# Will this change to a Trainium2 kernel pass its check?

The kernel runs 3 model parts in a row (internlm, longf, tinymoe) on the 8 cores of one Trainium2 chip. It is written with Tile and Bass and kept as a source tree under src/, which a build step joins into one file. The check builds it, runs it in the instruction-level simulator with the race detector on, and compares the outputs with a reference. The source before the change passes.

## The change

~~~diff
--- a/src/longf/near.py
+++ b/src/longf/near.py
@@ -73,7 +73,7 @@
     rows.gather(link, plan.near_out_rows[:], plan.near_rows[:])
 def keep_rows(k, plan, which):
     source, op, name = ((plan.near_rows, ALU.mult, "g_m"), (plan.own_out, ALU.add, "b_m"))[which]
-    spread = half_tiles(k, "spread", NEAR_OWN)
+    spread = [k.sums.take("spread", [NEAR_OWN, HALF], F32) for _ in range(2)]
     wide_chain(k, spread, [(k.consts.row(ROW_NORMS + NORMS.index(name), ROWS, NEAR_OWN), plan.rows[:])], True, True)
     for half, bank in zip(HALVES, spread):
         k.nc.vector.tensor_tensor(plan.own_out[:, half], source[:, half], bank[:], op)
--- a/src/score.py
+++ b/src/score.py
@@ -80,16 +80,16 @@
     near_attend(0), mix(4), near_attend(1), near(0), warm(2), near_attend(2), near_attend(3),
     flip_rows(), weigh2(0), mark(2), load_small(), load_lift(0, 1, after=2), load_lift(1, after=2), near_out(4),
     near(1), far_out(3), near(2), far_out(2), near(3), near(4), near(5), near(6),
-    weigh2(1), merge_gains(), flip2(3), project2(3),
-    near(7), near(8), mark_sent(3), load_lower(0, after=3), load_lift(2), flip_heads2(3), far_out(4), far_out(0), near_out(0), load_own(),
+    weigh2(1), far_out(4), merge_gains(), far_out(0),
+    near(7), near_out(0), near(8), mark_sent(3), flip2(3), project2(3), load_lower(0, after=3), load_lift(2), flip_heads2(3), load_own(),
 )
 TINYMOE = (
     flip3(), keep3(), far_out(1), links(1), weigh2(2), lift(0, 0), flip_weights2(0), lift(0, 1), mix2(0), flip_weights2(1), weigh2(3),
     lift(0, 2), mix2(1), flip_weights2(2), lift(0, 3), mix2(2), flip_weights2(3), lift(1, 0), mix2(3), own(0), load_lower(1), load_lift(3),
-    load_lower(2), scales(), send_far(), lift(1, 1), lift(1, 2), factors(), gate(0), lift(1, 3), gate(1), near(9),
-    spread_norm(0), spread_norm(1), near(10), lower(0), lift(2, 0), lift(2, 1), own(1), lift(2, 2), lift(2, 3), own(2), mark_sent(6),
-    load_lift(4, after=6), load_lower(3), load_lower(4), gate(2), lower(1), expert(3), own_lift(0), own_lift(1), own_lift(2),
+    load_lower(2), load_lift(4), scales(), send_far(), near(9), lift(1, 1), lift(1, 2), near(10), factors(), gate(0), lift(1, 3), gate(1),
+    spread_norm(0), spread_norm(1), lower(0), lift(2, 0), lift(2, 1), own(1), lift(2, 2), lift(2, 3), own(2), mark_sent(6),
+    load_lower(3, after=6), load_lower(4), gate(2), lower(1), expert(3), own_lift(0), own_lift(1), own_lift(2),
     own_lower(0), own_lower(1), own(3), own_lower(2), own_lower(3), own(4),
-    store_near(1, 2, 3, 4), store_far(), expert(4), lower(4), finish(0), own(5), own(6), finish(1), finish(2),
+    store_near(1, 2, 3, 4), store_far(), expert(4), lower(4), finish(0), own(5), own(6), wake(8), finish(1), finish(2),
 )
 
--- a/src/tinymoe/output.py
+++ b/src/tinymoe/output.py
@@ -19,7 +19,13 @@
     for c, total in enumerate(plan.totals):
         columns = slice(c * BANK_COLUMNS, (c + 1) * BANK_COLUMNS)
         k.nc.tensor.matmul(total[:], lhsT=owners, rhs=plan.parts[:, columns], start=False, stop=True, skip_group_check=True)
-        copy(k.nc, ("act", "dve", "act")[c], mine[:, columns], total[:])
+        if c < len(plan.totals) - 1:
+            copy(k.nc, ("act", "dve")[c], mine[:, columns], total[:])
+            continue
+        half = BANK_COLUMNS // 2
+        for n, engine in enumerate(("act", "dve")):
+            some = slice(n * half, (n + 1) * half)
+            copy(k.nc, engine, mine[:, columns][:, some], total[:, some])
     plan.landed = link.to_first([plan.y_all[:]], [(lambda rank: plan.y_all[rank * OWN : (rank + 1) * OWN, :], mine)])
 def store(k, plan):
     k.nc.sync.dma_start(out=k.outs[2][:, :], in_=plan.y_all[:])
~~~

## Review

The change reorders src/score.py, takes the spread banks from k.sums, and splits the last output copy. What do the steps in src/score.py name?

~~~text
$ cat -n src/score.py | sed -n '1,80p'
1	from typing import NamedTuple
2	class Step(NamedTuple):
3	    name: str
4	    numbers: tuple
5	    after: int | None
6	def step(name):
7	    return lambda *numbers, after=None: Step(name, numbers, after)
8	stats = step("stats")
9	flip = step("flip")
10	spread_gain = step("spread_gain")
11	scale = step("scale")
12	load_w_o = step("load_w_o")
13	project = step("project")
14	turn = step("turn")
15	flip_heads = step("flip_heads")
16	weigh = step("weigh")
17	flip_weights = step("flip_weights")
18	mix = step("mix")
19	begin_weights = step("begin_weights")
20	end_weights = step("end_weights")
21	near_out = step("near_out")
22	far_out = step("far_out")
23	send_far = step("send_far")
24	store_near = step("store_near")
25	store_far = step("store_far")
26	late_consts = step("late_consts")
27	near_consts = step("near_consts")
28	flip2 = step("flip2")
29	project2 = step("project2")
30	flip_heads2 = step("flip_heads2")
31	links = step("links")
32	load_own = step("load_own")
33	weigh2 = step("weigh2")
34	flip_weights2 = step("flip_weights2")
35	mix2 = step("mix2")
36	near_attend = step("near_attend")
37	near = step("near")
38	own = step("own")
39	own_lift = step("own_lift")
40	own_lower = step("own_lower")
41	spread_norm = step("spread_norm")
42	mark = step("mark")
43	mark_sent = step("mark_sent")
44	hold_sends = step("hold_sends")
45	wake = step("wake")
46	warm = step("warm")
47	load_heads = step("load_heads")
48	load_biases = step("load_biases")
49	load_rows = step("load_rows")
50	load_small = step("load_small")
51	flip_rows = step("flip_rows")
52	scales = step("scales")
53	merge_gains = step("merge_gains")
54	keep3 = step("keep3")
55	flip3 = step("flip3")
56	factors = step("factors")
57	lift = step("lift")
58	gate = step("gate")
59	lower = step("lower")
60	expert = step("expert")
61	finish = step("finish")
62	load_lift = step("load_lift")
63	load_lower = step("load_lower")
64	INTERNLM = (
65	    spread_gain(), wake(20), scale(0), flip(0), stats(0), load_biases(), load_rows(),
66	    project(0, 0), project(0, 1), scale(1), flip(1), stats(1), scale(2), project(0, 2), project(0, 3), turn(0), load_w_o(), stats(2),
67	    load_heads(), project(1, 0), project(1, 1), flip(2), project(1, 2), scale(3), flip_heads(0), weigh(0), project(1, 3),
68	    turn(1), stats(3),
69	    project(2, 0), project(2, 1), flip_heads(1), flip_weights(0), flip(3), weigh(1), mix(0), project(2, 2), scale(4),
70	    project(2, 3), turn(2), stats(4), late_consts(),
71	    project(3, 0), flip_heads(2), flip_weights(1), project(3, 1), mix(1), weigh(2), flip(4), project(3, 2), project(3, 3),
72	    turn(3), flip_weights(2), project(4, 0), flip_heads(3), mix(2), weigh(3), project(4, 1), project(4, 2), project(4, 3),
73	    flip_weights(3), turn(4), mix(3), near_out(1), flip_heads(4), begin_weights(4), near_out(2), end_weights(4), near_out(3),
74	)
75	CROSSING = (
76	    links(0), near_consts(), flip2(0), project2(0), flip2(1), flip_heads2(0), project2(1), flip2(2), mark(1),
77	    load_lift(0, 0, after=1), flip_heads2(1), project2(2), flip_weights(4), flip_heads2(2),
78	)
79	LONGF = (
80	    near_attend(0), mix(4), near_attend(1), near(0), warm(2), near_attend(2), near_attend(3),
~~~

The change itself uses k.sums.take with the name spread. Where in src/ are k.sums and half_tiles defined and used?

~~~text
$ grep -rnE 'sums|half_tiles|spread' src
src/tinymoe/tokens.py:32:    total = k.sums.take("squares", [TOKENS, 1], F32)
src/tinymoe/tokens.py:43:    root = k.sums.take("root", [P, TOKENS], F32)
src/tinymoe/tokens.py:46:    factor = k.sums.take("factor", [P, EXPERTS, TOKENS], F32)
src/tinymoe/experts.py:11:def lift(k, plan, x, quarter, sums):
src/tinymoe/experts.py:14:        sums += lift_banks(k, 1)
src/tinymoe/experts.py:15:    lift_matrix(k, plan, (plan.gate, plan.up)[which][x], sums[which], (2 * half, 2 * half + 1))
src/tinymoe/experts.py:16:def gate(k, plan, x, sums):
src/tinymoe/experts.py:20:    nc.vector.tensor_tensor(gated[:], sums[0][:], plan.root[:].unsqueeze(1).to_broadcast(wide), ALU.mult)
src/tinymoe/experts.py:22:    nc.vector.tensor_tensor(lifted[:], sums[1][:], plan.factor[:, x, :].unsqueeze(1).to_broadcast(wide), ALU.mult)
src/tinymoe/experts.py:25:def lower(k, plan, x, hidden, sums):
src/tinymoe/experts.py:26:    for c, bank in enumerate(sums):
src/tinymoe/output.py:5:def partial(k, plan, sums):
src/tinymoe/output.py:6:    for c, bank in enumerate(sums):
src/tinymoe/pipeline.py:10:    def step(self, k, plan, x, before, sums):
src/tinymoe/pipeline.py:19:            (self.lowered, 1): [plan.down[x - 1], before, *sums, plan.hT],
src/tinymoe/pipeline.py:24:            lower(k, plan, x - 1, before, sums).then_inc(self.lowered, 1)
src/score.py:10:spread_gain = step("spread_gain")
src/score.py:41:spread_norm = step("spread_norm")
src/score.py:65:    spread_gain(), wake(20), scale(0), flip(0), stats(0), load_biases(), load_rows(),
src/score.py:90:    spread_norm(0), spread_norm(1), near(10), lower(0), lift(2, 0), lift(2, 1), own(1), lift(2, 2), lift(2, 3), own(2), mark_sent(6),
src/schedule.py:56:            "spread_gain": lambda: tokens1.spread_gain(k, p),
src/schedule.py:91:            lambda: near.norm_sums(k, self.link, p),
src/schedule.py:119:            "spread_norm": lambda n: own.spread_norm(k, p, n),
src/schedule.py:139:        sums, hidden = {}, {}
src/schedule.py:142:                experts3.lift(k, p, x, quarter, sums.setdefault(x, []))
src/schedule.py:144:            hidden[x] = experts3.gate(k, p, x, sums[x])
src/schedule.py:147:            hidden[x] = pipeline.step(k, p, x, hidden[x - 1], self.sums)
src/schedule.py:150:                self.sums = experts3.output_banks(k)
src/schedule.py:151:            experts3.lower(k, p, x, hidden[x], self.sums)
src/schedule.py:153:            lambda: (output3.partial(k, p, self.sums), output3.scatter(self.link, p), output3.residual(k, p, self.two.own_out)),
src/internlm/tokens.py:12:def spread_gain(k, plan):
src/internlm/tokens.py:15:        columns, bank = slice(n * size, (n + 1) * size), k.spread.take("gain", [P, size], F32)
src/internlm/attention.py:37:    out = (k.sums if i == TILES - 1 else k.mixes).take("mix", [HEAD, QUERIES, P], F32)
src/common/consts.py:23:        self.spread_owners(self.owned[:, PAD : PAD + ROWS])
src/common/consts.py:33:    def spread_owners(self, out):
src/common/program.py:14:        self.spread = Banks(self.arena, [2, 3, 4, 5])
src/common/program.py:24:        self.sums = Banks(self.arena, [6, 7])
src/longf/near.py:19:    k.consts.spread_owners(plan.near_owners[:])
src/longf/near.py:20:def half_tiles(k, name, count=NEAR):
src/longf/near.py:26:    out = plan.near_out = half_tiles(k, "near_out")
(57 lines in all)
~~~

k.sums is Banks over banks 6 and 7 at src/common/program.py line 24, built on self.arena. How does src/common/arena.py place a tile on a bank?

~~~text
$ cat -n src/common/arena.py | sed -n '1,80p'
1	from math import prod
2	from src.common.types import BYTES
3	SLOT = 36_864
4	A, B, C, D = (n * SLOT for n in range(4))
5	SMALL = 4 * SLOT
6	END = 212_800
7	BANK = 2048
8	PHASES = ("load", "attn1", "proj1", "attn2", "crit2", "ffn2", "moe", "moe2", "out")
9	def size_of(shape, dtype):
10	    return -(-prod(shape[1:]) * BYTES[dtype] // 32) * 32
11	class Arena:
12	    def __init__(self, tc, stack):
13	        self.pool = stack.enter_context(tc.sbuf_pool(name="arena", bufs=1))
14	        self.banks = stack.enter_context(tc.psum_pool(name="banks", bufs=1))
15	        self.spots = []
16	        self.count = 0
17	    def fresh(self, name):
18	        self.count += 1
19	        return f"{name}_{self.count}"
20	    def claim(self, name, at, size, life):
21	        first, last = (PHASES.index(x) for x in (life.split("-") * 2)[:2])
22	        assert at % 32 == 0 and at + size <= END, (name, at, size)
23	        for other, lo, hi, since, until in self.spots:
24	            clash = at < hi and lo < at + size and first <= until and since <= last
25	            assert not clash, f"{name} and {other} share bytes"
26	        self.spots.append((name, at, at + size, first, last))
27	    def put(self, name, shape, dtype, at):
28	        label = self.fresh(name)
29	        return self.pool.tile(list(shape), dtype, name=label, tag=label, offset=at)
30	    def sbuf(self, name, shape, dtype, at, life):
31	        self.claim(name, at, size_of(shape, dtype), life)
32	        return self.put(name, shape, dtype, at)
33	    def psum(self, name, shape, dtype, bank):
34	        assert bank + -(-prod(shape[1:]) * BYTES[dtype] // BANK) <= 8, name
35	        label = self.fresh(name)
36	        return self.banks.tile(list(shape), dtype, name=label, tag=label, offset=bank * BANK)
37	class Area:
38	    def __init__(self, arena, start, end):
39	        self.arena, self.at, self.end = arena, start, end
40	    def _room(self, name, shape, dtype, count=1):
41	        at = self.at
42	        self.at += size_of(shape, dtype) * count
43	        assert self.at <= self.end, f"{name} ends at {self.at}, past {self.end}"
44	        return at
45	    def take(self, name, shape, dtype, life):
46	        return self.arena.sbuf(name, shape, dtype, self._room(name, shape, dtype), life)
47	    def ring(self, name, shape, dtype, count, life):
48	        return Ring(self.arena, name, shape, dtype, self._room(name, shape, dtype, count), count, life)
49	class Banks:
50	    def __init__(self, arena, banks, width=1):
51	        self.arena, self.places, self.turn = arena, banks[::width], 0
52	    def take(self, name, shape, dtype):
53	        bank = self.places[self.turn % len(self.places)]
54	        self.turn += 1
55	        return self.arena.psum(name, shape, dtype, bank)
56	class Ring:
57	    def __init__(self, arena, name, shape, dtype, at, count, life):
58	        self.arena, self.name, self.shape, self.dtype, self.at, self.count, self.turn = arena, name, list(shape), dtype, at, count, 0
59	        self.size = size_of(shape, dtype)
60	        arena.claim(name, at, self.size * count, life)
61	    def take(self):
62	        at = self.at + self.size * (self.turn % self.count)
63	        self.turn += 1
64	        return self.arena.put(self.name, self.shape, self.dtype, at)
~~~

src/common/arena.py answered it in part: Banks.take cycles through its list by a turn counter and each psum tile gets a fresh tag (lines 33 to 36), so ordering of overlaps rests on Tile itself. What does the second half of src/schedule.py hold for near and wake?

~~~text
$ cat -n src/schedule.py | sed -n '81,160p'
81	        tile = attention2.tile_group
82	        near_steps = (
83	            lambda: near.begin_projection(k, p, self.one),
84	            lambda: near.end_projection(k, p),
85	            lambda: near.norm_mid(k, p),
86	            lambda: near.flip_mid(k, p),
87	            lambda: near.lift(k, p),
88	            lambda: near.begin_lower(k, p),
89	            lambda: near.lower(k, self.link, p),
90	            lambda: near.sum_parts(k, p),
91	            lambda: near.norm_sums(k, self.link, p),
92	            lambda: near.keep_rows(k, p, 0),
93	            lambda: near.keep_rows(k, p, 1),
94	        )
95	        near_attention = (
96	            lambda: attention2.score_heads(k, p, group),
97	            lambda: attention2.soften(k, p, group),
98	            lambda: attention2.flip_weights(k, p, group),
99	            lambda: (attention2.mix_values(k, p, group, p.near_mix[:]), attention2.gather_near(self.link, p)),
100	        )
101	        own_steps = (
102	            lambda: attention2.scatter_own(self.link, p),
103	            lambda: own.project(k, p),
104	            lambda: own.gather_mid(k, self.link, p),
105	            lambda: own.scatter_parts(self.link, p, 0),
106	            lambda: own.scatter_parts(self.link, p, 1),
107	            lambda: own.finish(k, p),
108	            lambda: own.send(self.link, p),
109	        )
110	        return {
111	            "mark": lambda n: k.marks.pass_by(k.nc.tensor, n),
112	            "mark_sent": lambda n: k.marks.pass_by(k.nc.gpsimd, n),
113	            "hold_sends": lambda n: k.marks.hold_sends(n),
114	            "late_consts": lambda: k.consts.late(),
115	            "wake": lambda n: keep_warm(k.nc, k.flips.take("warm", [P, P], F32)[:], k.consts.ident[:], n),
116	            "warm": lambda n, bank=0: keep_warm(k.nc, k.arena.psum("warm", [P, 512], F32, bank)[:], p.w_o[:, 0, 0:512], 2 * n),
117	            "near_consts": lambda: near.constants(k, p),
118	            "flip_rows": lambda: params2.flip_rows(k, p),
119	            "spread_norm": lambda n: own.spread_norm(k, p, n),
120	            "flip2": lambda j: tokens2.flip_tokens(k, p, self.one, j),
121	            "project2": lambda j: qkv2.project(k, p, j),
122	            "flip_heads2": lambda j: qkv2.flip_heads(k, p, j),
123	            "links": lambda n: (near_links, last_links)[n](),
124	            "load_heads": lambda: self.load(loads2.head_loads(k, p, self.pool_core)),
125	            "load_biases": lambda: self.load(loads2.bias_loads(k, p, self.core)),
126	            "load_rows": lambda: self.load(loads2.row_loads(k, p)),
127	            "load_own": lambda: loads2.load_own_rows(k, p, self.one),
128	            "weigh2": lambda j: attention2.weigh(k, p, tile(j)),
129	            "flip_weights2": lambda j: attention2.flip_weights(k, p, tile(j)),
130	            "mix2": lambda j: attention2.mix_values(k, p, tile(j), attention2.owned(p, j)),
131	            "near_attend": lambda n: near_attention[n](),
132	            "near": lambda n: near_steps[n](),
133	            "own": lambda n: own_steps[n](),
134	            "own_lift": lambda f: own.lift(k, p, f),
135	            "own_lower": lambda j: [own.lower(k, p, j, h) for h in range(2)],
136	        }
137	    def tinymoe(self):
138	        k, p = self.k, self.three
139	        sums, hidden = {}, {}
140	        def lift(x, *quarters):
141	            for quarter in quarters or range(4):
142	                experts3.lift(k, p, x, quarter, sums.setdefault(x, []))
143	        def gate(x):
144	            hidden[x] = experts3.gate(k, p, x, sums[x])
145	        pipeline = Pipeline(k.tc)
146	        def step(x):
147	            hidden[x] = pipeline.step(k, p, x, hidden[x - 1], self.sums)
148	        def lower(x):
149	            if x == 0:
150	                self.sums = experts3.output_banks(k)
151	            experts3.lower(k, p, x, hidden[x], self.sums)
152	        last_steps = (
153	            lambda: (output3.partial(k, p, self.sums), output3.scatter(self.link, p), output3.residual(k, p, self.two.own_out)),
154	            lambda: output3.finish(k, self.link, p, self.two.near_owners[:]),
155	            lambda: self.link.collect(
156	                [self.two.landed, p.landed],
157	                lambda: (own.store_output(k, self.two), output3.store(k, p)),
158	                ENGINE.SP,
159	                ENGINE.Activation,
160	            ),
~~~

src/schedule.py lines 82 to 135 tied near(9) to keep_rows and wake to k.flips. Hazards: banks 6 and 7 shared by spread, wake(8) over a live bank, and the split copy. How does finish map in the rest of src/schedule.py?

~~~text
$ cat -n src/schedule.py | sed -n '160,215p'
160	            ),
161	        )
162	        return {
163	            "load_small": lambda: self.load(loads3.small_loads(k, p)),
164	            "load_lift": lambda x, *which: self.load(loads3.lift_loads(k, p, x, which or (0, 1))),
165	            "load_lower": lambda x: self.load(loads3.lower_loads(k, p, x)),
166	            "merge_gains": lambda: tokens3.merge_gains(k, p, self.two),
167	            "flip3": lambda: tokens3.flip_tokens(k, p, self.two),
168	            "keep3": lambda: tokens3.keep_tokens(k, p, self.two),
169	            "scales": lambda: tokens3.scales(k, p),
170	            "factors": lambda: tokens3.factors(k, p),
171	            "lift": lift,
172	            "gate": gate,
173	            "lower": lower,
174	            "expert": step,
175	            "finish": lambda n: last_steps[n](),
176	        }
177	def run(tc, ins, outs, stack):
178	    with tc.manual_schedule():
179	        s = Schedule(Program(tc, ins, outs, stack))
180	        s.begin()
181	        for steps in (score.INTERNLM, score.CROSSING, score.LONGF, score.TINYMOE):
182	            s.play(steps)
183	        s.links.close()
~~~

The steps are played inside tc.manual_schedule() (src/schedule.py line 178). For banks 6 and 7, when do squares, root and factor in src/tinymoe/tokens.py take and release their k.sums tiles around near(9)?

~~~text
$ cat -n src/tinymoe/tokens.py | sed -n '1,60p'
1	from src.common.norms import scale_and_shift
2	from src.common.pe import chain, flip
3	from src.common.types import ALU, BF16, F32, FN, P
4	from src.longf.config import NORMS, ROW_NORMS
5	from src.longf.params import norm_of, pair_columns
6	from src.tinymoe.config import EPS, EXPERTS, SOURCE_WIDTH, STEPS, TOKENS
7	SOURCE_STEPS = SOURCE_WIDTH // P
8	ORDER = [n + at for n in range(SOURCE_STEPS) for at in range(0, STEPS, SOURCE_STEPS)]
9	def merge_gains(k, plan, before):
10	    for which in range(2):
11	        row = ROW_NORMS + NORMS.index(("g_m", "b_m")[which])
12	        source = before.params[:, SOURCE_STEPS : 2 * SOURCE_STEPS, row]
13	        for at in range(0, STEPS, SOURCE_STEPS):
14	            gain = plan.gain_raw[:].rearrange("p s b -> p (s b)")[:, at : at + SOURCE_STEPS]
15	            k.nc.vector.tensor_tensor(plan.merged[:, which, at : at + SOURCE_STEPS], source, gain, ALU.mult)
16	def flip_tokens(k, plan, before):
17	    plan.banks = []
18	    for b in range(2):
19	        bank = k.flips.take("flip", [P, SOURCE_STEPS // 2, TOKENS], BF16)
20	        flip(k.nc, bank, [before.near_out_rows[:, pair_columns(n)] for n in range(b, SOURCE_STEPS, 2)], k.consts.ident)
21	        plan.banks.append(bank)
22	    for n in ORDER:
23	        gain, bias = (plan.merged[:, which, n : n + 1] for which in range(2))
24	        scale_and_shift(k.nc, ("dve", "act")[n % 2], plan.hT[:, n, :], plan.banks[n % 2][:, n % SOURCE_STEPS // 2, :], gain, bias)
25	def keep_tokens(k, plan, before):
26	    for n in range(SOURCE_STEPS):
27	        gain, bias = norm_of(before, "m", n, pairs=True)
28	        scale_and_shift(k.nc, ("dve", "act")[n % 2], plan.yT[:, n, :], plan.banks[n % 2][:, n // 2, :], gain, bias)
29	def scales(k, plan):
30	    nc = k.nc
31	    nc.scalar.activation(plan.squares[:], plan.yT[:], FN.Square)
32	    total = k.sums.take("squares", [TOKENS, 1], F32)
33	    chain(nc, total[:], [(plan.squares[:, n, :], k.consts.one[:]) for n in range(SOURCE_STEPS)])
34	    nc.vector.tensor_scalar(plan.scale[:], total[:], scalar1=1.0 / SOURCE_WIDTH, scalar2=EPS, op0=ALU.mult, op1=ALU.add)
35	    nc.gpsimd.tensor_tensor(plan.scale[:], plan.scale[:], k.consts.half[:TOKENS, :], ALU.pow)
36	    nc.vector.tensor_copy(plan.high[:], plan.scale[:])
37	    nc.vector.tensor_tensor(plan.low[:], plan.scale[:], plan.high[:], ALU.subtract)
38	    for n, part in enumerate((plan.high, plan.low)):
39	        nc.vector.tensor_scalar_mul(plan.scales[:, n, :], k.consts.ident[:TOKENS, :TOKENS], part[:])
40	def factors(k, plan):
41	    nc = k.nc
42	    both = [plan.scales[:, n, :] for n in range(2)]
43	    root = k.sums.take("root", [P, TOKENS], F32)
44	    chain(nc, root[:], [(k.consts.one[:TOKENS, :].to_broadcast([TOKENS, P]), scale) for scale in both])
45	    nc.vector.tensor_copy(plan.root[:], root[:])
46	    factor = k.sums.take("factor", [P, EXPERTS, TOKENS], F32)
47	    for x in range(EXPERTS):
48	        chain(nc, factor[:, x, :], [(plan.gates[:, x : x + 1].to_broadcast([TOKENS, P]), scale) for scale in both])
49	    nc.vector.tensor_copy(plan.factor[:], factor[:])
~~~

src/tinymoe/tokens.py lines 32 to 49 show that squares, root and factor are each read out by a vector instruction in the step that takes them; in the changed order scales(), with squares, stands before near(9), and factors(), with root and factor, after near(10). For wake(8), where do plan.totals of src/tinymoe/output.py lie and when are they first written?

~~~text
$ cat -n src/tinymoe/output.py | sed -n '1,30p'
1	from src.common import rows
2	from src.common.evac import copy
3	from src.common.types import F32
4	from src.tinymoe.config import BANK_COLUMNS, OWN, SOURCE_WIDTH, WIDTH
5	def partial(k, plan, sums):
6	    for c, bank in enumerate(sums):
7	        copy(k.nc, "act", plan.part[:, c * BANK_COLUMNS : (c + 1) * BANK_COLUMNS], bank[:])
8	def scatter(link, plan):
9	    rows.scatter(link, plan.parts[:], plan.part[:])
10	def residual(k, plan, rows):
11	    plan.totals = [k.arena.psum("total3", [OWN, BANK_COLUMNS], F32, bank) for bank in (1, 6, 7)]
12	    for at in range(0, WIDTH, BANK_COLUMNS // 2):
13	        c, n = divmod(at, BANK_COLUMNS)
14	        source = rows[:, at % SOURCE_WIDTH : at % SOURCE_WIDTH + BANK_COLUMNS // 2]
15	        out = plan.totals[c][:, n : n + BANK_COLUMNS // 2]
16	        k.nc.tensor.matmul(out, lhsT=k.consts.ident[0:OWN, 0:OWN], rhs=source, start=n == 0, stop=False, skip_group_check=True)
17	def finish(k, link, plan, owners):
18	    mine = plan.y_all[0:OWN, :]
19	    for c, total in enumerate(plan.totals):
20	        columns = slice(c * BANK_COLUMNS, (c + 1) * BANK_COLUMNS)
21	        k.nc.tensor.matmul(total[:], lhsT=owners, rhs=plan.parts[:, columns], start=False, stop=True, skip_group_check=True)
22	        copy(k.nc, ("act", "dve", "act")[c], mine[:, columns], total[:])
23	    plan.landed = link.to_first([plan.y_all[:]], [(lambda rank: plan.y_all[rank * OWN : (rank + 1) * OWN, :], mine)])
24	def store(k, plan):
25	    k.nc.sync.dma_start(out=k.outs[2][:, :], in_=plan.y_all[:])
~~~

src/tinymoe/output.py line 11 puts the totals in banks 1, 6 and 7 from finish(0) on, and finish(1) still reads them, while wake(8) stands between and takes from k.flips. Which lines of src/ take from k.flips, so that the turn at wake(8) can be counted?

~~~text
$ grep -rnE 'flips|^TILES|^STEPS|^PAIRS|^HEADS|^HIDDEN_STEPS|^QUERIES|for .* in .*GROUP' src
src/tinymoe/tokens.py:19:        bank = k.flips.take("flip", [P, SOURCE_STEPS // 2, TOKENS], BF16)
src/tinymoe/config.py:6:STEPS = WIDTH // 128
src/tinymoe/config.py:7:HIDDEN_STEPS = HIDDEN // 128
src/schedule.py:115:            "wake": lambda n: keep_warm(k.nc, k.flips.take("warm", [P, P], F32)[:], k.consts.ident[:], n),
src/internlm/tokens.py:31:        bank = k.flips.take("flip", [P, HALF, P], BF16)
src/internlm/config.py:3:TILES = TOKENS // 128
src/internlm/config.py:7:QUERIES = 2
src/internlm/config.py:8:STEPS = WIDTH // 128
src/internlm/qkv.py:34:    bank = k.flips.take("flip", [P, TURNED, P], BF16)
src/common/consts.py:4:TILES = 4
src/common/program.py:13:        self.flips = Banks(self.arena, [0, 1])
src/longf/params.py:8:    bank = k.flips.take("flip", [P, BLOCKS, 8], BF16)
src/longf/tokens.py:9:    bank = k.flips.take("flip", [P, STEPS, P], BF16)
src/longf/config.py:3:TILES = TOKENS // 128
src/longf/config.py:5:HEADS = 2
src/longf/config.py:7:STEPS = WIDTH // 128
src/longf/config.py:10:HIDDEN_STEPS = HIDDEN // 8 // 128
src/longf/near.py:41:        bank = k.flips.take("flip", [P, STEPS // 2, NEAR], BF16)
src/longf/attention.py:44:        bank = k.flips.take("flip", [P, len(group.keys), group.count], BF16)
src/longf/qkv.py:12:    bank = k.flips.take("flip", [P, 2, P], BF16)
~~~

k.flips lies over banks 0 and 1 (src/common/program.py line 13). The grep listed k.flips takes in tinymoe/tokens.py, schedule.py, internlm/tokens.py, internlm/qkv.py, and longf/params.py, tokens.py, near.py, attention.py and qkv.py, nine in all. In src/internlm, which function and loop hold the take at tokens.py line 31?

~~~text
$ grep -rnE '^ *(def|for|if|return|while) |flips|HALF|TURNED' src/internlm
src/internlm/tokens.py:7:HALF = STEPS // 2
src/internlm/tokens.py:8:def near_columns(core):
src/internlm/tokens.py:9:    return bass.ds(core * NEAR_COLUMNS, NEAR_COLUMNS)
src/internlm/tokens.py:10:def far_columns(core):
src/internlm/tokens.py:11:    return bass.ds(core * FAR_COLUMNS + READ, FAR_COLUMNS)
src/internlm/tokens.py:12:def spread_gain(k, plan):
src/internlm/tokens.py:14:    for n in range(4):
src/internlm/tokens.py:18:def scale_tokens(k, plan, i):
src/internlm/tokens.py:21:def statistics(k, plan, i, core):
src/internlm/tokens.py:27:def flip_tokens(k, plan, i):
src/internlm/tokens.py:30:    for half, engine in enumerate(("dve", "act")):
src/internlm/tokens.py:31:        bank = k.flips.take("flip", [P, HALF, P], BF16)
src/internlm/tokens.py:32:        flip(k.nc, bank, [blocks[:, half * HALF + s, :] for s in range(HALF)], k.consts.ident)
src/internlm/tokens.py:33:        copy(k.nc, engine, xT[:, half * HALF : (half + 1) * HALF, :], bank[:])
src/internlm/config.py:9:TURNED = QUERIES + 1
src/internlm/output.py:6:def project_columns(k, banks, plan, i, w, x):
src/internlm/output.py:10:    return out
src/internlm/output.py:11:def own_far(plan, i):
src/internlm/output.py:12:    return plan.y_far[:, i * FAR_COLUMNS : (i + 1) * FAR_COLUMNS]
src/internlm/output.py:13:def own_first(plan):
src/internlm/output.py:14:    return plan.y_far[:, TILES * FAR_COLUMNS :]
src/internlm/output.py:15:def project_near(k, link, plan, i):
src/internlm/output.py:17:    if i == 0:
src/internlm/output.py:23:def project_far(k, plan, i):
src/internlm/output.py:26:def send_far(link, plan):
src/internlm/output.py:28:def store_near(k, plan, tiles):
src/internlm/output.py:29:    def store():
src/internlm/output.py:30:        for i in tiles:
src/internlm/output.py:34:def store_far(k, link, plan):
src/internlm/output.py:36:    def others(rows, first, width):
src/internlm/output.py:37:        return rows[:, first + width : first + CORES * width].rearrange("t (r c) -> t r c", c=width)
src/internlm/output.py:38:    def store():
src/internlm/output.py:42:        for i in range(TILES):
src/internlm/plan.py:4:from src.internlm.config import ANGLE_PARTS, CHUNKS, FAR_COLUMNS, HEAD, NEAR_COLUMNS, PACK, QUERIES, STEPS, TILES, TURNED, WEIGHTS, WIDTH
src/internlm/plan.py:6:    def __init__(self, k):
src/internlm/plan.py:11:        for c in range(CHUNKS):
src/internlm/plan.py:13:            for name, width in WEIGHTS:
src/internlm/plan.py:40:        self.raw = s.ring("raw", [P, TURNED, HEAD], BF16, 1, "attn1")
src/internlm/plan.py:41:        self.qk = s.ring("qk", [P, TURNED, HEAD], BF16, 1, "attn1")
src/internlm/plan.py:42:        self.part = s.ring("part", [P, 2, TURNED, HEAD], BF16, 1, "attn1")
(74 lines in all)
~~~

src/internlm/tokens.py lines 30 and 31 take twice in each flip, so flip(0) to flip(4) take ten; the qkv.py lines are not among those printed. In src/longf, which functions and loops hold the takes in params.py, tokens.py, attention.py and qkv.py?

~~~text
$ grep -rnE 'def (flip\w*|tile_group|near_group)|flips\.take|^    for |^class |^        for b|^HEADS' src/longf
src/longf/params.py:7:def flip_rows(k, plan):
src/longf/params.py:8:    bank = k.flips.take("flip", [P, BLOCKS, 8], BF16)
src/longf/params.py:10:    for n, columns in enumerate(blocks):
src/longf/tokens.py:7:def flip_tokens(k, plan, before, j):
src/longf/tokens.py:9:    bank = k.flips.take("flip", [P, STEPS, P], BF16)
src/longf/config.py:5:HEADS = 2
src/longf/near.py:13:    for n, pick in enumerate(plan.picks):
src/longf/near.py:23:    for h in halves:
src/longf/near.py:39:def flip_mid(k, plan):
src/longf/near.py:40:    for h, engine in enumerate(("act", "dve")):
src/longf/near.py:41:        bank = k.flips.take("flip", [P, STEPS // 2, NEAR], BF16)
src/longf/near.py:51:    for f in range(HIDDEN_STEPS):
src/longf/near.py:58:    for s in range(STEPS):
src/longf/near.py:64:    for h, engine in enumerate(("act", "dve")):
src/longf/near.py:78:    for half, bank in zip(HALVES, spread):
src/longf/plan.py:5:class Plan:
src/longf/own.py:28:    for n, (lhsT, w) in enumerate(pairs):
src/longf/own.py:36:    for s in range(STEPS):
src/longf/own.py:43:    for h in range(2):
src/longf/own.py:65:    for h in range(2):
src/longf/own.py:67:        for b in range(BLOCKS):
src/longf/own.py:75:    for out, op, n in ((plan.wide[:], ALU.mult, 0), (rows_of(plan, 0), ALU.add, 1)):
src/longf/own.py:81:    for h, queue in enumerate((k.nc.scalar, k.nc.sync)):
src/longf/attention.py:8:class Group:
src/longf/attention.py:12:def near_group():
src/longf/attention.py:14:def tile_group(j):
src/longf/attention.py:28:    for last, (at, mask) in enumerate(adds, 1):
src/longf/attention.py:41:def flip_weights(k, plan, group):
src/longf/attention.py:43:    for h, engine in enumerate(("dve", "act")):
src/longf/attention.py:44:        bank = k.flips.take("flip", [P, len(group.keys), group.count], BF16)
src/longf/attention.py:52:    for h in range(HEADS):
src/longf/loads.py:12:    for n, name in enumerate("qkv"):
src/longf/loads.py:18:    for n, name in enumerate("qkv"):
src/longf/loads.py:21:    for row, name in ((ROW_O, "b_o"), (ROW_DOWN, "b_down"), *((ROW_NORMS + n, name) for n, name in enumerate(NORMS))):
src/longf/loads.py:25:    for name in ("w_o", "w_up", "w_down"):
src/longf/loads.py:29:    for rank, _ in arms(k.tc, ENGINE.SP):
src/longf/qkv.py:11:def flip_heads(k, plan, j):
src/longf/qkv.py:12:    bank = k.flips.take("flip", [P, 2, P], BF16)
~~~

src/longf shows one take each in flip_rows, flip_tokens and flip_heads, and two each in flip_mid and flip_weights (near.py lines 40 to 41, attention.py lines 43 to 44). Parity at wake(8) now hangs on src/internlm/qkv.py. Does line 34 take once per step, and in which step?

~~~text
$ cat -n src/internlm/qkv.py | sed -n '10,50p'
10	        at = 0
11	        for tile in plan.w[s // size]:
12	            width = tile.shape[-1]
13	            start, stop = (s, at) == (0, 0), s == STEPS - 1 and at + width == QKV
14	            rhs = tile[:, s % size, :]
15	            k.nc.tensor.matmul(out[:, at : at + width], lhsT=xT[:, s, :], rhs=rhs, start=start, stop=stop, skip_group_check=True)
16	            at += width
17	def turn_heads(k, plan, i):
18	    nc = k.nc
19	    root, qkv = plan.root[:, i : i + 1], plan.projected[i]
20	    raw, part, qk = plan.raw.take(), plan.part.take(), plan.qk.take()
21	    scaled(nc, "act", raw[:].rearrange("t h e -> t (h e)"), qkv[:, 0 : TURNED * HEAD], root)
22	    scaled(nc, "act", plan.v[:, i, :], qkv[:, TURNED * HEAD :], root)
23	    pairs, straight, crossed, out = (t.rearrange("t h (two e) -> t h two e", two=2) for t in (raw[:], part[:, 0], part[:, 1], qk[:]))
24	    cos, sin = plan.angles_of(i)
25	    cos = cos.unsqueeze(1).unsqueeze(1).to_broadcast([P, TURNED, 2, HEAD // 2])
26	    sin = sin.unsqueeze(1).to_broadcast([P, TURNED, HEAD // 2])
27	    nc.vector.tensor_tensor(straight, pairs, cos, ALU.mult)
28	    for half in range(2):
29	        nc.vector.tensor_tensor(crossed[:, :, half, :], pairs[:, :, 1 - half, :], sin, ALU.mult)
30	    for half, op in enumerate((ALU.subtract, ALU.add)):
31	        nc.vector.tensor_tensor(out[:, :, half, :], straight[:, :, half, :], crossed[:, :, half, :], op)
32	    plan.heads[i] = qk
33	def flip_heads(k, plan, i):
34	    bank = k.flips.take("flip", [P, TURNED, P], BF16)
35	    flip(k.nc, bank, [plan.heads[i][:, h, :] for h in range(TURNED)], k.consts.ident)
36	    copy(k.nc, "dve", plan.qkT[:, i], bank[:])
~~~

src/internlm/qkv.py line 34 takes once per flip_heads, so 1 + 10 + 5 + 4 + 4 + 2 + 1 + 2 + 2 + 8 = 39 takes (wake, flip, flip_heads, flip2, flip_heads2, near_attend, flip_rows, flip_mid, flip3, flip_weights2) precede wake(8), giving index 1, bank 1. Does keep_warm write that bank on the PE?

~~~text
$ grep -rnE 'def keep_warm|matmul|transpose|range\(' src/common/pe.py
6:        last = nc.tensor.matmul(out, lhsT=lhsT, rhs=rhs, start=start and n == 0, stop=stop and n == len(pairs) - 1)
10:        nc.tensor.transpose(out[: prod(block.shape[1:]), n, :], block, ident[: block.shape[0], : block.shape[0]])
12:    return [ap[:, at : at + width] for at in range(0, ap.shape[-1], width)]
13:def keep_warm(nc, out, rows, count):
14:    for _ in range(count):
15:        nc.tensor.matmul(out, lhsT=rows[:, 0:P], rhs=rows, start=True, stop=True)
~~~

Yes: keep_warm issues PE matmuls with start=True into the taken bank (src/common/pe.py lines 13 to 15), so wake(8) writes bank 1 while totals[0] is live. The open question is what the check reports for it.

## Verdict

1. The diff takes spread from k.sums, moves near(9), splits a copy, and adds wake(8) between finish(0) and finish(1).
2. Spread: squares, root and factor (tinymoe/tokens.py 32-49) are read out in their own steps. For these three tiles this hazard is closed.
3. The split copy reads disjoint halves after the same matmul (tinymoe/output.py 21). Likely harmless.
4. Weightiest: totals[0] lies in bank 1 (tinymoe/output.py 11), written by PE in finish(0) and used again by PE in finish(1). Before, no k.flips take stood between.
5. Now wake(8) follows 39 takes: wake 1, flip 10, flip_heads 5, flip2 4, flip_heads2 4, near_attend 2, flip_rows 1, flip_mid 2, flip3 2, flip_weights2 8. Index 39 mod 2 is 1, so bank 1 (program.py 13, arena.py 53).
6. keep_warm writes it by PE matmul (pe.py 15), while totals[0] still needs the later PE matmul in finish(1). finish(1) is written after wake(8), and the steps are played inside tc.manual_schedule() (schedule.py 178): the build likely reports a deadlock.

Forecast: deadlock.

## The check

~~~text
tile_stack_internlm_longf_tinymoe.py: 40 modules, 1530 lines
E   concourse.bass_interp.DeadlockException: Deadlock detected!
E   Tile warm_363_4111 (needed by I-4112, InstMatmult from src/common/pe.py:15) is waiting for a slot of tag 'warm_363' (without tag= or offset=, a tile's tag is its name) of pool 'banks' (bufs=1); live tiles on the bytes of that tag's free slots: total3_358_3940.
E   If tiles on the same bytes must be live at the same time, give one of them other bytes, for example with offset= or a larger ring window.
Core 0 deadlocked waiting for tile slot warm_363_4111 (space=PSUM, bytes=262144, tag=Some("warm_363_banks_100")) in I-4112
(cores stuck: [0]; every core's waits and its program are in check.log)
1 failed
~~~

## Finding the cause

The output confirmed the forecast: warm_363 waits at src/common/pe.py line 15 for total3_358 on the same bytes. The warm tile needs a bank apart from 1, 6 and 7. Which banks do the expert output tiles in src/tinymoe/experts.py take, and which lines draw on k.own, k.lone and k.lifts?

~~~text
$ grep -rnE 'k\.(own|lone|lifts|arena\.psum)|def output_banks|arena\.psum' src
src/tinymoe/experts.py:6:    return [k.lifts.take("lift", [P, HIDDEN_STEPS, TOKENS], F32) for _ in range(count)]
src/tinymoe/experts.py:32:def output_banks(k):
src/tinymoe/experts.py:33:    return [k.arena.psum("down3", [TOKENS, BANK_COLUMNS], F32, bank) for bank in (1, 6, 7)][: WIDTH // BANK_COLUMNS]
src/tinymoe/output.py:11:    plan.totals = [k.arena.psum("total3", [OWN, BANK_COLUMNS], F32, bank) for bank in (1, 6, 7)]
src/schedule.py:116:            "warm": lambda n, bank=0: keep_warm(k.nc, k.arena.psum("warm", [P, 512], F32, bank)[:], p.w_o[:, 0, 0:512], 2 * n),
src/common/arena.py:55:        return self.arena.psum(name, shape, dtype, bank)
src/longf/own.py:25:    out = k.lone.take("out2", [P, HALF], F32)
src/longf/own.py:34:    bank = k.lone.take("flip", [P, BLOCKS, P], BF16)
src/longf/own.py:48:    bank = k.own.take("hidden2", [P, TOKENS], F32)
src/longf/own.py:54:    bank = k.own.take("down2", [P, HALF], F32)
src/longf/own.py:64:    bank = k.lone.take("rows", [P, HALF], F32)
~~~

src/tinymoe/experts.py line 33 puts down3 in banks 1, 6 and 7, the lifts lie in banks 2 to 5 (line 6), and the k.lone and k.own takes of longf/own.py lie in 0, 4 and 5. Does src/tinymoe/pipeline.py finish with the lift banks of expert(4) before lower(4) reads the hidden tile?

~~~text
$ cat -n src/tinymoe/pipeline.py | sed -n '1,45p'
1	from src.common.types import ALU, FN, P
2	from src.tinymoe.config import HIDDEN_STEPS, TOKENS
3	from src.tinymoe.experts import lift_banks, lift_matrix, lower
4	WIDE = [P, HIDDEN_STEPS, TOKENS]
5	class Pipeline:
6	    def __init__(self, tc):
7	        self.lifted, self.scaled, self.opened, self.closed, self.lowered = (
8	            tc.alloc_semaphore(f"expert_{name}") for name in ("lifted", "scaled", "opened", "closed", "lowered")
9	        )
10	    def step(self, k, plan, x, before, sums):
11	        nc = k.nc
12	        banks, gated, lifted, hidden = lift_banks(k), plan.gated.take(), plan.lifted.take(), plan.hidden.take()
13	        matrices = (plan.gate[x], plan.up[x])
14	        done = {
15	            (self.lifted, 2): list(matrices),
16	            (self.scaled, 2): [*banks, plan.root, plan.factor],
17	            (self.opened, 1): [],
18	            (self.closed, 1): [gated, lifted, hidden],
19	            (self.lowered, 1): [plan.down[x - 1], before, *sums, plan.hT],
20	        }
21	        with k.tc.tile_critical(name=f"expert_{x}", done=done):
22	            for w, bank in zip(matrices, banks):
23	                lift_matrix(k, plan, w, bank, range(HIDDEN_STEPS)).then_inc(self.lifted, 1)
24	            lower(k, plan, x - 1, before, sums).then_inc(self.lowered, 1)
25	            self._open(nc, plan, x, banks, gated, lifted, hidden)
26	        return hidden
27	    def _open(self, nc, plan, x, banks, gated, lifted, hidden):
28	        root, factor = (t.unsqueeze(1).to_broadcast(WIDE) for t in (plan.root[:], plan.factor[:, x, :]))
29	        nc.vector.wait_ge(self.lifted, 1)
30	        nc.vector.tensor_tensor(gated[:], banks[0][:], root, ALU.mult).then_inc(self.scaled, 1)
31	        nc.scalar.wait_ge(self.scaled, 1)
32	        nc.scalar.activation(gated[:], gated[:], FN.Silu).then_inc(self.opened, 1)
33	        nc.vector.wait_ge(self.lifted, 2)
34	        nc.vector.tensor_tensor(lifted[:], banks[1][:], factor, ALU.mult).then_inc(self.scaled, 1)
35	        nc.vector.wait_ge(self.scaled, 2)
36	        nc.vector.wait_ge(self.opened, 1)
37	        nc.vector.tensor_tensor(hidden[:], gated[:], lifted[:], ALU.mult).then_inc(self.closed, 1)
~~~

Yes: src/tinymoe/pipeline.py lines 30 to 37 read both lift banks before hidden is written, and lower(4) needs hidden. Does the kernel pass once wake can name a bank and wake(8) uses bank 4?

The message says that warm_363, written by the matmul at src/common/pe.py line 15, waits for a slot whose bytes hold total3_358. That is wake(8), which the change put between finish(0) and finish(1) in src/score.py. It takes from k.flips over banks 0 and 1 (src/common/program.py line 13); 39 takes precede it, so Banks.take gives bank 1. The residual in finish(0) has written totals[0] to bank 1 (src/tinymoe/output.py line 11), and the last use of that tile follows a PE matmul in finish(1), which the written order puts behind wake(8). The warm matmul waits for its own successor on PE. Bank 4 was last used by own_lower or the lifts, both read out before finish(0).

~~~diff
--- a/src/schedule.py
+++ b/src/schedule.py
@@ -112,7 +112,12 @@
             "mark_sent": lambda n: k.marks.pass_by(k.nc.gpsimd, n),
             "hold_sends": lambda n: k.marks.hold_sends(n),
             "late_consts": lambda: k.consts.late(),
-            "wake": lambda n: keep_warm(k.nc, k.flips.take("warm", [P, P], F32)[:], k.consts.ident[:], n),
+            "wake": lambda n, bank=None: keep_warm(
+                k.nc,
+                (k.flips.take("warm", [P, P], F32) if bank is None else k.arena.psum("warm", [P, P], F32, bank))[:],
+                k.consts.ident[:],
+                n,
+            ),
             "warm": lambda n, bank=0: keep_warm(k.nc, k.arena.psum("warm", [P, 512], F32, bank)[:], p.w_o[:, 0, 0:512], 2 * n),
             "near_consts": lambda: near.constants(k, p),
             "flip_rows": lambda: params2.flip_rows(k, p),
--- a/src/score.py
+++ b/src/score.py
@@ -90,6 +90,6 @@
     spread_norm(0), spread_norm(1), lower(0), lift(2, 0), lift(2, 1), own(1), lift(2, 2), lift(2, 3), own(2), mark_sent(6),
     load_lower(3, after=6), load_lower(4), gate(2), lower(1), expert(3), own_lift(0), own_lift(1), own_lift(2),
     own_lower(0), own_lower(1), own(3), own_lower(2), own_lower(3), own(4),
-    store_near(1, 2, 3, 4), store_far(), expert(4), lower(4), finish(0), own(5), own(6), wake(8), finish(1), finish(2),
+    store_near(1, 2, 3, 4), store_far(), expert(4), lower(4), finish(0), own(5), own(6), wake(8, 4), finish(1), finish(2),
 )
 
~~~

The build should no longer stop at the warm tile, since bank 4 has no live tile there and wake(20) keeps its turn in k.flips. The check likely passes.

~~~text
tile_stack_internlm_longf_tinymoe.py: 40 modules, 1535 lines
Relative error of output 0 in the simulator: 3.708e-03
Relative error of output 1 in the simulator: 6.815e-03
Relative error of output 2 in the simulator: 7.846e-03
1 passed
~~~

The fix was run again with one part left out at a time (lines of the changed kernel):
- src/schedule.py:115: needed; without it: E   TypeError: schedule__Schedule.longf.<locals>.<lambda>() takes 1 positional argument but 2 were given
- src/score.py:93: needed; without it: E   concourse.bass_interp.DeadlockException: Deadlock detected!

## Why

The change put wake(8) between finish(0) and finish(1) in src/score.py. Its PSUM tile came from k.flips, banks 0 and 1; after 39 takes the turn fell on bank 1. There finish(0) had started a total3 tile (src/tinymoe/output.py lines 11 and 16), whose completing PE matmul and copy stand in finish(1), behind wake(8). The build's message shows warm_363, written by the PE matmul at src/common/pe.py line 15, waiting for bytes where total3_358 was live. With wake(8, 4) and the rest of the change kept, the check passed; without that src/score.py edit it deadlocked again.

In these runs, a warm tile taken between the start and the completion of a total on the same bank failed, one on bank 4 held, and the source before the change had no wake there.

Read before the verdict: src/score.py:1-80, src/common/arena.py:1-80, src/schedule.py:81-160, src/schedule.py:160-215, src/tinymoe/tokens.py:1-60, src/tinymoe/output.py:1-30, src/internlm/qkv.py:10-50.
